# Will this change to a Trainium2 kernel pass its check?

The kernel runs 3 model parts in a row (gemma, jetmoe, whisper) on the 8 cores of one Trainium2 chip. It is written with Tile and Bass and kept as a source tree under src/, which a build step joins into one file. The check builds it, runs it in the instruction-level simulator with the race detector on, and compares the outputs with a reference. The source before the change passes.

## The change

~~~diff
--- a/src/common/base.py
+++ b/src/common/base.py
@@ -7,6 +7,7 @@
 PE, DVE, ACT, POOL, SP = ENGINE.PE, ENGINE.DVE, ENGINE.Activation, ENGINE.Pool, ENGINE.SP
 P = 128
 N_CORES = 8
+DIE = 4
 ALL = [list(range(N_CORES))]
 EIGHT = ("core_a", "core_b", "hbm")
 PAIRS = ("core_a", "core_b")
--- a/src/common/exchange.py
+++ b/src/common/exchange.py
@@ -1,6 +1,6 @@
 import concourse.bass as bass
 from concourse.kernels.custom_comms import collective
-from src.common.base import ALL, ALU
+from src.common.base import ALL, ALU, DIE
 from src.common.peers import Peers
 RING = 51
 EVERY_ENGINE = 16
@@ -73,6 +73,26 @@
         every = [piece for parity in range(2) for _, pieces in moves(parity) for piece in pieces]
         self._sent(lane, EVERY_ENGINE, [src for _, src in every])
         self.announce((arrived, EVERY_ENGINE, [dst for dst, _ in every]))
+    def direct(self, flips, pieces, buffers, sources, announce=True):
+        arrived, lane, counts = self.arrivals.pop(0), self._lane(), set()
+        for arm, rank in self.peers.arms():
+            transfers, count = [], 0
+            for flip in flips:
+                to, mask = self.peers.reach(arm, rank ^ flip)
+                if flip < DIE:
+                    mine = sum(1 << e for e in range(DIE * flip, DIE * (flip + 1)))
+                    assert mask & mine == mine, (arm.logical, mask)
+                    mask = mine
+                transfers.append(self._transfer(to, mask, pieces(rank), arrived))
+                count += mask.bit_count()
+            self.cc.remote_dma_fused(transfers, local_sem=lane)
+            counts.add(count)
+        (count,) = counts
+        self._sent(lane, count, sources)
+        arrival = arrived, count, buffers
+        if announce:
+            self.announce(arrival)
+        return arrival
     def root(self, pieces, buffers, lane=True, own=False, wait=True):
         arrived, lane = self.arrivals.pop(0), self._lane(lane)
         if lane is not None:
--- a/src/gemma/mlp.py
+++ b/src/gemma/mlp.py
@@ -1,4 +1,4 @@
-from src.common.base import ACTF, ALU, N_CORES, P, SP, ts
+from src.common.base import ACTF, ALU, DIE, N_CORES, P, SP, ts
 from src.common.matmul import accumulate, accumulate_in_parts
 from src.gemma.config import COLS, D, KD, NG
 from src.gemma.norm import add_residual, scale, weigh
@@ -48,8 +48,8 @@
     k.ex_hid.gather(k.hid[t, g][:], k.hid_mine[n % len(k.hid_mine)][:])
 ORDER = [(g, r, j) for g in range(NG) for r in range(N_CORES) for j in range(3)]
 LAST_GROUP = (NG - 1) * N_CORES * 3
-SHARE_BEHIND, FINISH_BEHIND = 8, 60
-CUTS = ((LAST_GROUP,), (LAST_GROUP, LAST_GROUP + SHARE_BEHIND), (SHARE_BEHIND,), (SHARE_BEHIND, FINISH_BEHIND))
+SHARE_BEHIND, FINISH_BEHIND = 8, (36, 60)
+CUTS = ((LAST_GROUP,), (LAST_GROUP, LAST_GROUP + SHARE_BEHIND), (SHARE_BEHIND,), (SHARE_BEHIND, *FINISH_BEHIND))
 def down(k, t):
     y = k.bank("y2", [P, COLS], turn=t)
     pairs = [(k.hid[t, g][:, r, j, :], k.w_down[9 * r + 3 * g + j]) for g, r, j in ORDER]
@@ -57,9 +57,21 @@
     weigh(k, t, "z", y[:], k.g_m2[:], k.zg[t][:])
 def finish(k, t):
     add_residual(k, t, "z", k.y_mine[t][:], k.zg[t][:], k.x1[:, t, :])
-    k.ex_out.gather(k.y_all[t][:], k.y_mine[t][:])
+    spread(k, t, k.y_mine[t][:])
 def send_residual(k, t):
-    k.ex_out.gather(k.y_all[t][:], k.x1[:, t, :])
+    spread(k, t, k.x1[:, t, :])
+def spread(k, t, mine):
+    every = k.y_all[t][:]
+    pieces = lambda rank: [(every[:, rank, :], mine)]
+    k.ex_out.direct((DIE,), pieces, [every], [mine])
+    k.on_die[t] = k.ex_out.direct(range(DIE), pieces, [every], [mine], announce=False)
+def pass_on(k, t):
+    every = k.y_all[t][:]
+    passed = k.ex_out.direct(
+        range(1, DIE), lambda rank: [(every[:, rank ^ DIE, :], every[:, rank ^ DIE, :])], [every], [every], announce=False
+    )
+    k.ex_out.announce(k.on_die[t])
+    k.ex_out.announce(passed)
 def send_unscaled(k, t):
     k.ex_out.gather(k.zg_all[:], k.zg[t][:])
 def finish_here(k, t, first):
--- a/src/gemma/order.py
+++ b/src/gemma/order.py
@@ -10,7 +10,7 @@
 from src.gemma.config import COLS, D, KD, NG, NT
 from src.gemma.loads import load_attention, load_columns, load_down, load_first_group, load_gate_up
 from src.gemma.mlp import (
-    down, finish, finish_here, gate_up, gate_up_pipeline, send_hidden, send_residual, send_unscaled, store,
+    down, finish, finish_here, gate_up, gate_up_pipeline, pass_on, send_hidden, send_residual, send_unscaled, store,
 )
 from src.gemma.norm import make_gain, make_row_gain, share
 from src.gemma.oproj import mlp_input, mlp_scale, output_projection, residual
@@ -144,7 +144,8 @@
     k.y_all = [k.tile("w2", f"y{t}", [P, N_CORES, COLS], at=GEMMA_Y[0] - GEMMA["w2"][0] + t * 2 * D) for t in range(NT)]
     k.zg = [k.tile("wr", f"zg{t}", [P, COLS], F32) for t in range(NT - 1)] + [k.tile("wr", "zg3", [P, COLS])]
     k.zg_all = k.tile("wr", "zg_all", [P, N_CORES, COLS])
-    k.ex_out = Exchange(k.net, [tile[:] for tile in (*k.y_all, k.zg_all)], sends=5, lanes=5, stream="out")
+    k.ex_out = Exchange(k.net, [tile[:] for tile in (*k.y_all, k.zg_all)], sends=13, lanes=8, stream="out")
+    k.on_die = {}
     products = [down(k, t) for t in range(NT)]
     k.hidden_sent = next(products[0])
     run(products[1], 1)
@@ -152,23 +153,27 @@
     run(products[0])
     for t in (1, 2, 3):
         run(products[t], 1)
+        if t == 3:
+            k.ex_hid.settle()
+            k.ex.settle()
         share(k, t - 1, "z")
         if t == 2:
             send_residual(k, 3)
         if t == 3:
-            k.ex_hid.settle()
-            k.ex.settle()
+            pass_on(k, 3)
             finish(k, 0)
-            finish(k, 1)
-            k.ex_out.release(k.x1)
         yield
         if t == 3:
-            run(products[t], 1)
-            finish(k, 2)
+            for earlier in (1, 2):
+                run(products[t], 1)
+                pass_on(k, earlier - 1)
+                finish(k, earlier)
+            k.ex_out.release(k.x1)
         run(products[t])
     yield
     share(k, 3, "z")
     send_unscaled(k, 3)
+    pass_on(k, 2)
     yield
     yield from finish_here(k, 3, first)
     k.ex_hid.settle()
~~~

## Review

The change replaces the gathers of finish and send_residual in ex_out by direct sends and a later pass_on; send_unscaled keeps its gather. This look asks how Exchange in src/common/exchange.py sets lanes, arrivals, announcements and waits.

~~~text
$ cat -n src/common/exchange.py | sed -n '1,80p'
1	import concourse.bass as bass
2	from concourse.kernels.custom_comms import collective
3	from src.common.base import ALL, ALU
4	from src.common.peers import Peers
5	RING = 51
6	EVERY_ENGINE = 16
7	class Net:
8	    def __init__(self, tc):
9	        self.tc, self.nc, self.peers, self.opened = tc, tc.nc, Peers(tc), 0
10	    def block(self, buffers, slots, stream):
11	        n = slots if self.opened else RING
12	        self.opened += 1
13	        return self.tc.collective(replica_groups=ALL, shared_outs=list(buffers), sems=n, stream=stream)
14	class Exchange:
15	    def __init__(self, net, buffers, sends, lanes, stream=None, tally=False):
16	        self.tc, self.nc, self.peers = net.tc, net.nc, net.peers
17	        self.block = net.block(buffers, sends + lanes, stream)
18	        self.cc = self.block.__enter__()
19	        slots = list(self.cc.sems)[-(sends + lanes) :]
20	        self.arrivals, self.lanes, self.tally = slots[:sends], slots[sends:], tally
21	        self.unread = []
22	        self.to_root = []
23	        self.at_root = []
24	    def _lane(self, wanted=True):
25	        if not wanted:
26	            return None
27	        lane = self.lanes.pop(0)
28	        self.lanes.append(lane)
29	        while not self.tally and any(u[0] is lane for u in self.unread):
30	            self._settle_oldest()
31	        return lane
32	    def _close(self):
33	        if self.block is not None:
34	            self.block.__exit__(None, None, None)
35	            self.block = None
36	    def _sent(self, lane, count, sources):
37	        self._close()
38	        if lane is not None:
39	            self.unread.append((lane, count, sources))
40	    @property
41	    def last_send(self):
42	        return self.cc.last_trigger
43	    def everyone(self, dst, src, announce=True, lane=True, **pattern):
44	        arrived, lane = self.arrivals.pop(0), self._lane(lane)
45	        how = {} if lane is None else {"local_sem": lane}
46	        inc = self.cc.remote_dma_broadcast_einops(dst, src, remote_sem=arrived, **how, **pattern)
47	        self._sent(lane, self.nc.gpsimd.remote_dma_broadcast_local_sem_inc, [src])
48	        if announce:
49	            self.announce((arrived, inc, [dst]))
50	        return arrived, inc, [dst]
51	    def scatter(self, dst, src, pattern, **how):
52	        return self.everyone(dst, src, rearrange=pattern, **how)
53	    def gather(self, dst, src):
54	        free = " ".join("abcd"[: len(src.shape) - 1])
55	        return self.everyone(dst, src, repeat=f"R p {free} -> S p R {free}")
56	    def announce(self, arrival):
57	        sem, inc, buffers = arrival
58	        self.cc.wait_inc(sem, inc, acquire=buffers)
59	    def _transfer(self, to, mask, pieces, arrived):
60	        pieces = [([src], [bass.Dst(dst, rid=to.rid, pnc=to.pnc, write_sem=arrived.sem)]) for dst, src in pieces]
61	        return bass.RemoteDMATransfer(dma_engine_mask=mask, pieces=pieces, alu_op=bass.HOSTGEN_ALU_COPY)
62	    def pair(self, moves):
63	        arrived, lane = self.arrivals.pop(0), self._lane()
64	        share = EVERY_ENGINE // len(moves(0))
65	        for arm, rank in self.peers.arms():
66	            transfers = []
67	            for n, (flip, pieces) in enumerate(moves(rank % 2)):
68	                to, mask = self.peers.reach(arm, rank ^ flip)
69	                mine = sum(1 << e for e in range(n * share, (n + 1) * share))
70	                assert mask & mine == mine, (arm.logical, mask)
71	                transfers.append(self._transfer(to, mine, pieces, arrived))
72	            self.cc.remote_dma_fused(transfers, local_sem=lane)
73	        every = [piece for parity in range(2) for _, pieces in moves(parity) for piece in pieces]
74	        self._sent(lane, EVERY_ENGINE, [src for _, src in every])
75	        self.announce((arrived, EVERY_ENGINE, [dst for dst, _ in every]))
76	    def root(self, pieces, buffers, lane=True, own=False, wait=True):
77	        arrived, lane = self.arrivals.pop(0), self._lane(lane)
78	        if lane is not None:
79	            self.to_root.append((lane, [src for _, src in pieces(0)]))
80	        for arm, rank in self.peers.arms():
~~~

Exchange pops one arrival per send, rotates lanes and closes its collective block in _sent at the first send; announce then registers wait_inc with acquire buffers. This look asks how settle, _settle_oldest and release treat the unread sends.

~~~text
$ cat -n src/common/exchange.py | sed -n '76,150p'
76	    def root(self, pieces, buffers, lane=True, own=False, wait=True):
77	        arrived, lane = self.arrivals.pop(0), self._lane(lane)
78	        if lane is not None:
79	            self.to_root.append((lane, [src for _, src in pieces(0)]))
80	        for arm, rank in self.peers.arms():
81	            to, mask = self.peers.reach(arm, 0)
82	            if rank or own:
83	                how = {} if lane is None else {"local_sem": lane}
84	                self.cc.remote_dma_fused([self._transfer(to, mask, pieces(rank), arrived)], **how)
85	            if not rank and wait:
86	                self._wait_at_root(arrived, own, mask, buffers)
87	        self._close()
88	        if not wait:
89	            self.at_root.append((arrived, own))
90	    def _wait_at_root(self, arrived, own, mask, buffers):
91	        increments = self.peers.root_increments + own * mask.bit_count()
92	        self.cc.wait_inc(arrived, increments, acquire=list(buffers))
93	    def root_arrived(self, buffers):
94	        for arm, rank in self.peers.arms():
95	            mask = self.peers.reach(arm, 0)[1]
96	            sent = [s for s, (_, own) in zip(self.to_root, self.at_root) if rank or own]
97	            for lane in {id(lane): lane for lane, _ in sent}.values():
98	                sources = [sources for other, sources in sent if other is lane]
99	                count = len(sources) * mask.bit_count()
100	                self.cc.wait_inc(lane, count, acquire_for_writing=sum(sources, []), block_collective=True)
101	            for arrived, own in () if rank else self.at_root:
102	                self._wait_at_root(arrived, own, mask, buffers)
103	        self.at_root, self.to_root = [], []
104	    def _settle_oldest(self):
105	        lane, count, sources = self.unread.pop(0)
106	        self.cc.wait_inc(lane, count, acquire_for_writing=sources, block_collective=True)
107	    def release(self, tile):
108	        while any(src.tensor.name == tile[:].tensor.name for u in self.unread for src in u[2]):
109	            self._settle_oldest()
110	    def settle(self):
111	        if self.tally and self.unread:
112	            sources = [src for u in self.unread for src in u[2]]
113	            self.unread = [(self.unread[0][0], sum(u[1] for u in self.unread), sources)]
114	        while self.unread:
115	            self._settle_oldest()
116	def sum_over_cores(tc, part, total):
117	    collective(tc, "AllReduce", ALU.add, ALL, ins=[part], outs=[total])
118	def gather_over_cores(tc, part, every):
119	    collective(tc, "AllGather", ALU.bypass, ALL, ins=[part], outs=[every])
~~~

In exchange.py, pair asserts each mask and sums sixteen engines per send. This look asks what Peers.reach and Peers.arms return.

~~~text
$ cat -n src/common/peers.py | sed -n '1,80p'
1	from concourse.libnrt import ArmIdentity
2	from concourse.replica_groups import get_dma_mask_from_physical
3	from src.common.base import N_CORES, POOL
4	ARMS = 128
5	class Peers:
6	    def __init__(self, tc):
7	        self.tc = tc
8	        self.cores = [ArmIdentity(i, n=ARMS) for i in range(ARMS)]
9	        self.by_logical = {core.logical: core for core in self.cores}
10	        sums = {
11	            sum(self.reach(self.by_logical[chip + r], 0)[1].bit_count() for r in range(1, N_CORES))
12	            for chip in range(0, ARMS, N_CORES)
13	        }
14	        (self.root_increments,) = sums
15	    def arms(self, engines=(POOL,)):
16	        for arm in self.tc.SwitchCoreId(list(engines), n=ARMS):
17	            yield arm, arm.logical % N_CORES
18	    def registers(self, engine, queue, values):
19	        nc = self.tc.nc
20	        regs = {name: nc.alloc_register(engine=engine, name="core_" + name) for name in values}
21	        for _, rank in self.arms([engine]):
22	            for name, value in values.items():
23	                queue.reg_mov(regs[name], value(rank))
24	        most = {name: max(value(r) for r in range(N_CORES)) for name, value in values.items()}
25	        return {
26	            name: nc.snap(reg, engines=[engine], donate=True, min_val=0, max_val=most[name])
27	            for name, reg in regs.items()
28	        }
29	    def reach(self, arm, rank):
30	        to = self.by_logical[arm.logical - arm.logical % N_CORES + rank].pa
31	        return to, get_dma_mask_from_physical(arm.pa.phys, to.phys)
~~~

Without tally, settling waits on the lane for the same count passed to _sent, and reach returns a mask from get_dma_mask_from_physical. The settle calls are moved by the change in src/gemma/order.py. This look asks which order the build issues sends, settles and products in before the change.

~~~text
$ cat -n src/gemma/order.py | sed -n '105,184p'
105	    u = [gate_up(k, 0, t, t) for t in range(NT)]
106	    run(u[0], 1)
107	    share(k, 2, "x")
108	    mlp_input(k, 2)
109	    run(u[0], 1)
110	    residual(k, 3)
111	    play((u[0], 1), (s[0], 1))
112	    share(k, 3, "x")
113	    mlp_input(k, 3)
114	    play((u[1], 1), s[0], u[0], (u[1], 1), (s[1], 1), (u[1], 1), s[1], u[1], (u[2], 3), (s[2], 1))
115	    k.ex.settle()
116	    k.rows["z"] = k.tile("keep", "rows_z", [P, P], F32, at=XS_AT)
117	    k.ex_hid = Exchange(k.net, [tile[:] for tile in (*k.hid.values(), k.rows["z"])], sends=16, lanes=7, stream="hid")
118	    load_gate_up(k, 2, None)
119	    k.free("wo")
120	    load_down(k, [("wo", 8)])
121	    send_hidden(k, 0, 0, 0)
122	    send_hidden(k, 0, 1, 1)
123	    play((u[3], 1), s[2], u[2])
124	    send_hidden(k, 0, 2, 2)
125	    play((u[3], 1), (s[3], 1), (u[3], 1), s[3], u[3])
126	    send_hidden(k, 0, 3, 3)
127	    k.free("w0")
128	    load_down(k, [("w0", 21)])
129	def other_groups(k):
130	    for n in range(NT, NG * NT):
131	        g, t = divmod(n, NT)
132	        if n >= len(k.hid_mine):
133	            k.ex_hid.release(k.hid_mine[n % len(k.hid_mine)])
134	        gate_up_pipeline(k, g, t, n)
135	        send_hidden(k, g, t, n)
136	        if n == 7:
137	            k.free("w1")
138	            load_down(k, [("w1", 7)])
139	            yield
140	def output(k, first):
141	    k.free("w2", "wr")
142	    k.y_mine = [k.tile("w2", f"y_mine{t}", [P, COLS]) for t in range(NT - 1)]
143	    k.row["z"] = k.tile("w2", "row_z", [P, P], F32)
144	    k.y_all = [k.tile("w2", f"y{t}", [P, N_CORES, COLS], at=GEMMA_Y[0] - GEMMA["w2"][0] + t * 2 * D) for t in range(NT)]
145	    k.zg = [k.tile("wr", f"zg{t}", [P, COLS], F32) for t in range(NT - 1)] + [k.tile("wr", "zg3", [P, COLS])]
146	    k.zg_all = k.tile("wr", "zg_all", [P, N_CORES, COLS])
147	    k.ex_out = Exchange(k.net, [tile[:] for tile in (*k.y_all, k.zg_all)], sends=5, lanes=5, stream="out")
148	    products = [down(k, t) for t in range(NT)]
149	    k.hidden_sent = next(products[0])
150	    run(products[1], 1)
151	    yield
152	    run(products[0])
153	    for t in (1, 2, 3):
154	        run(products[t], 1)
155	        share(k, t - 1, "z")
156	        if t == 2:
157	            send_residual(k, 3)
158	        if t == 3:
159	            k.ex_hid.settle()
160	            k.ex.settle()
161	            finish(k, 0)
162	            finish(k, 1)
163	            k.ex_out.release(k.x1)
164	        yield
165	        if t == 3:
166	            run(products[t], 1)
167	            finish(k, 2)
168	        run(products[t])
169	    yield
170	    share(k, 3, "z")
171	    send_unscaled(k, 3)
172	    yield
173	    yield from finish_here(k, 3, first)
174	    k.ex_hid.settle()
175	    k.ex_out.settle()
176	def handed(k):
177	    return Handed([tile[:].rearrange("p r c -> p (r c)") for tile in k.y_all])
~~~

The settle lines are in order.py; CUTS and the new spread functions are in mlp.py. This look asks how down yields between parts, and what finish_here and store read.

~~~text
$ cat -n src/gemma/mlp.py | sed -n '28,105p'
28	    pe, dve, act = range(3)
29	    read = [*(k.w_all[name, g] for name in names), *k.w_rest.values(), k.h_main[t], k.h_rest[t]]
30	    r2 = k.r2[:, t : t + 1, :].to_broadcast([P, 3, P])
31	    with k.sections.counted(f"gate_up{n}", "step", 3) as s:
32	        multiplied = []
33	        for name in names:
34	            for j in range(3):
35	                last = accumulate(nc, ps[name][:, j, :], operands(k, name, g, t, j))
36	            multiplied.append(s.mark(last, pe, read if multiplied else ()))
37	        s.wait(nc.vector, multiplied[0])
38	        scaled_gate = nc.vector.tensor_tensor(out=gate[:], in0=ps["w_gate"][:], in1=r2, op=ALU.mult)
39	        s.wait(nc.scalar, s.mark(scaled_gate, dve, [ps["w_gate"]]))
40	        activation = nc.scalar.activation(out=gelu[:], in_=gate[:], func=ACTF.Gelu_apprx_tanh)
41	        activated = s.mark(activation, act, [gate])
42	        s.wait(nc.vector, multiplied[1])
43	        scaled_up = nc.vector.tensor_tensor(out=up[:], in0=ps["w_up"][:], in1=r2, op=ALU.mult)
44	        s.wait(nc.vector, activated, s.mark(scaled_up, dve, [ps["w_up"], k.r2]))
45	        hidden = nc.vector.tensor_tensor(out=h[:], in0=gelu[:], in1=up[:], op=ALU.mult)
46	        s.mark(hidden, dve, [gelu, up, h])
47	def send_hidden(k, g, t, n):
48	    k.ex_hid.gather(k.hid[t, g][:], k.hid_mine[n % len(k.hid_mine)][:])
49	ORDER = [(g, r, j) for g in range(NG) for r in range(N_CORES) for j in range(3)]
50	LAST_GROUP = (NG - 1) * N_CORES * 3
51	SHARE_BEHIND, FINISH_BEHIND = 8, 60
52	CUTS = ((LAST_GROUP,), (LAST_GROUP, LAST_GROUP + SHARE_BEHIND), (SHARE_BEHIND,), (SHARE_BEHIND, FINISH_BEHIND))
53	def down(k, t):
54	    y = k.bank("y2", [P, COLS], turn=t)
55	    pairs = [(k.hid[t, g][:, r, j, :], k.w_down[9 * r + 3 * g + j]) for g, r, j in ORDER]
56	    yield from accumulate_in_parts(k.nc, y[:], pairs, CUTS[t])
57	    weigh(k, t, "z", y[:], k.g_m2[:], k.zg[t][:])
58	def finish(k, t):
59	    add_residual(k, t, "z", k.y_mine[t][:], k.zg[t][:], k.x1[:, t, :])
60	    k.ex_out.gather(k.y_all[t][:], k.y_mine[t][:])
61	def send_residual(k, t):
62	    k.ex_out.gather(k.y_all[t][:], k.x1[:, t, :])
63	def send_unscaled(k, t):
64	    k.ex_out.gather(k.zg_all[:], k.zg[t][:])
65	def finish_here(k, t, first):
66	    y, zg = (tile[:].rearrange("p r c -> p (r c)") for tile in (k.y_all[t], k.zg_all))
67	    r = scale(k, t, "z")
68	    for cols in (slice(0, first), slice(first, D)):
69	        k.nc.vector.scalar_tensor_tensor(
70	            out=y[:, cols], in0=zg[:, cols], scalar=r, in1=y[:, cols], op0=ALU.mult, op1=ALU.add
71	        )
72	        yield
73	def store(k, t):
74	    for _, rank in k.net.peers.arms([SP]):
75	        if not rank:
76	            k.stream.store([(k.out[ts(t, P), :], k.y_all[t][:].rearrange("p r c -> p (r c)"))])
~~~

The output section in src/gemma/order.py lines 152 to 175 settles ex_hid and ex before finish. The change moves that ahead of share(k, 2, z). This look asks which Exchange share sends through and what add_residual and scale read.

~~~text
$ cat -n src/gemma/norm.py | sed -n '1,80p'
1	from src.common.base import ALU, F32, P
2	from src.common.matmul import spread_row
3	from src.common.norms import rsqrt_of_shares, share_column, square_sum
4	from src.gemma.config import COLS, EPS, ROOT_D
5	def make_gain(k, name, raw, shape):
6	    gain = k.tile("keep", name, shape, F32)
7	    k.nc.vector.tensor_scalar_add(gain[:], raw, 1.0)
8	    return gain
9	def make_row_gain(k, name, i):
10	    ps = k.bank("gain", [P, COLS], turn=i)
11	    spread_row(k.nc, ps[:], k.g2_raw[:, i, :], k.const)
12	    return make_gain(k, name, ps[:], [P, COLS])
13	def own_squares(k, values, total):
14	    square_sum(k.nc, k.junk[:, 0 : values.shape[1]], values, total, scale=ROOT_D)
15	def share(k, t, n):
16	    i, exchange = "yxz".index(n), k.ex_hid if n == "z" else k.ex
17	    rows = k.rows[n][32 * t : 32 * t + 8, :]
18	    row = k.row[n][32 * t : 32 * t + 1, :]
19	    k.last_row = share_column(k, exchange, k.shares[t][:, i : i + 1], row, rows, f"row_{n}", turn=t)
20	def scale(k, t, n):
21	    eight, i = slice(32 * t, 32 * t + 8), "yxz".index(n)
22	    r = k.r[t][:, 2 * i : 2 * i + 2]
23	    return rsqrt_of_shares(k, k.rows[n][eight, :], k.const.ones32[eight, 0:1], r, EPS, f"sum_{n}", turn=t)
24	def weigh(k, t, n, y, gain, out):
25	    i = "yxz".index(n)
26	    own_squares(k, y, k.shares[t][:, i : i + 1])
27	    k.nc.vector.tensor_tensor(out=out, in0=y, in1=gain, op=ALU.mult)
28	def add_residual(k, t, n, out, y, x):
29	    k.nc.vector.scalar_tensor_tensor(out=out, in0=y, scalar=scale(k, t, n), in1=x, op0=ALU.mult, op1=ALU.add)
~~~

Share takes ex_hid for z, so the moved ex.settle loses no z send; share(k, 2, z) now sends after the ex_hid settle, and line 174 settles again. The engines behind one mask are still open, as is the count the block's wait expects. This look asks where the collective context defines wait_inc.

~~~text
$ grep -rnE 'def (wait_inc|remote_dma_fused|remote_dma_broadcast_einops|last_trigger|collective|_flush|__exit__|__enter__)|block_collective' lib/concourse
(library or docs, not printed)
~~~

The grep pointed to tile.py lines 655 to 734 for pool waits and the signature of wait_inc. What does acquire mean there?

~~~text
$ cat -n lib/concourse/tile.py | sed -n '669,748p'
(library or docs, not printed)
~~~

According to the docstring of wait_inc in tile.py, when acquire= lists buffers filled by the sends of peers, this core's accesses to them traced later, reads as well as writes, are held until the announced arrivals are in. Hazards: readers traced before pass_on, ring slot overlap from 21 slots, mask assertion, lane counts, y_mine order. Who resumes output and who stores or reads the handed tiles?

~~~text
$ grep -rnE 'output\(|handed|store\(|Handed|other_groups|hidden_sent|last_row|last_send|finish_here|Net\(|\.net\b|collective\(|gather_over|sum_over' src
src/jetmoe/fallback.py:7:from src.common.exchange import gather_over_cores, sum_over_cores
src/jetmoe/fallback.py:50:    gather_over_cores(k.tc, own[:, :], every[:, :])
src/jetmoe/fallback.py:112:    sum_over_cores(tc, part[:, :], total[:, :])
src/jetmoe/order.py:4:from src.common.handover import Handed
src/jetmoe/order.py:37:def receive(k, handed):
src/jetmoe/order.py:38:    k.x = handed.columns(D)
src/jetmoe/order.py:77:    k.ex = Exchange(k.net, remote, sends=3 + len(BATCHES) + 2, lanes=len(BATCHES) + 1)
src/jetmoe/order.py:108:    k.rows_sent = k.ex.last_send
src/jetmoe/order.py:126:    k.ex_root = Exchange(k.net, [k.y[:]], sends=len(BATCHES) * TB, lanes=len(BATCHES), stream="root")
src/jetmoe/order.py:132:    return [lambda _, b=b: store(k, b) for b in range(TB)]
src/jetmoe/order.py:133:def handed(k):
src/jetmoe/order.py:134:    return Handed([k.x_next[:]])
src/jetmoe/loads.py:23:    for _, rank in k.net.peers.arms():
src/jetmoe/combine.py:35:def store(k, b):
src/jetmoe/combine.py:36:    for _, rank in k.net.peers.arms([SP]):
src/jetmoe/combine.py:38:            k.stream.store([(k.out[ts(b, P), :], k.y[:, b, :])])
src/whisper/mlp.py:111:def gather_output(k):
src/whisper/mlp.py:120:    k.stream.store([(out[:, 640:], flat[:, 640:])], queue=nc.scalar)
src/whisper/mlp.py:121:    k.stream.store([(out[:, 0:640], flat[:, 0:640])])
src/whisper/order.py:49:    k.ex = Exchange(k.net, [tile[:] for tile in k.remote], sends=20, lanes=1, tally=True)
src/whisper/order.py:57:def connect(k, handed):
src/whisper/order.py:58:    (x,) = handed.columns(D)
src/whisper/order.py:102:def self_output(k):
src/whisper/order.py:160:def cross_output(k, stores):
src/whisper/order.py:177:    gather_output(k)
src/whisper/project.py:56:    k.mark[name + "s"] = k.ex.last_send
src/whisper/plan.py:17:    for name, value in k.net.peers.registers(PE, k.nc.tensor, values).items():
src/schedule.py:15:        whisper.self_output(w)
src/schedule.py:18:        whisper.cross_output(w, stores=lambda: jetmoe.collected(j))
src/schedule.py:20:    mlp, tail = gemma.other_groups(g), gemma.output(g, first=jetmoe.D)
src/schedule.py:26:    jetmoe.prefetch(j, after=g.hidden_sent)
src/schedule.py:27:    jetmoe.receive(j, gemma.handed(g))
src/schedule.py:43:        gemma.store(g, t)
src/schedule.py:54:    whisper.connect(w, jetmoe.handed(j))
src/gemma/norm.py:19:    k.last_row = share_column(k, exchange, k.shares[t][:, i : i + 1], row, rows, f"row_{n}", turn=t)
src/gemma/mlp.py:65:def finish_here(k, t, first):
src/gemma/mlp.py:73:def store(k, t):
src/gemma/mlp.py:74:    for _, rank in k.net.peers.arms([SP]):
src/gemma/mlp.py:76:            k.stream.store([(k.out[ts(t, P), :], k.y_all[t][:].rearrange("p r c -> p (r c)"))])
src/gemma/order.py:4:from src.common.handover import Handed
(63 lines in all)
~~~

The schedule in src/schedule.py resumes gemma.output, receives its tiles at line 27 and stores them at line 43. What is traced at each yield of output, relative to every reader of y_all?

~~~text
$ cat -n src/schedule.py | sed -n '1,70p'
1	from src.common.steps import run
2	from src.gemma import order as gemma
3	from src.jetmoe import order as jetmoe
4	from src.whisper import order as whisper
5	def run_layers(program):
6	    with program.tc.manual_schedule():
7	        g, j, w = gemma.Gemma(program), jetmoe.Jetmoe(program), whisper.Whisper(program)
8	        gemma.attention(g)
9	        gemma.first_group(g)
10	        gemma_to_jetmoe(g, j)
11	        jetmoe.before_routed(j)
12	        jetmoe.routed(j)
13	        jetmoe_to_whisper(j, w)
14	        whisper.self_attention(w)
15	        whisper.self_output(w)
16	        whisper.cross_attention(w)
17	        whisper.cross_mixing(w)
18	        whisper.cross_output(w, stores=lambda: jetmoe.collected(j))
19	def gemma_to_jetmoe(g, j):
20	    mlp, tail = gemma.other_groups(g), gemma.output(g, first=jetmoe.D)
21	    run(mlp, 1)
22	    jetmoe.begin(j)
23	    run(mlp)
24	    jetmoe.route(j, 0)
25	    run(tail, 1)
26	    jetmoe.prefetch(j, after=g.hidden_sent)
27	    jetmoe.receive(j, gemma.handed(g))
28	    for t in range(3):
29	        run(tail, 1)
30	        if t == 0:
31	            jetmoe.load_routed(j, 1)
32	        else:
33	            jetmoe.route(j, t)
34	    run(tail, 1)
35	    jetmoe.tile_ahead(j, 0, between=lambda: run(tail, 1))
36	    jetmoe.tile_ahead(j, 1)
37	    run(tail, 1)
38	    jetmoe.load_routed(j, 2, after=g.last_sum)
39	    jetmoe.last_tiles(j)
40	    run(tail)
41	    jetmoe.connect(j)
42	    for t in range(4):
43	        gemma.store(g, t)
44	    jetmoe.load_shared_down(j)
45	    jetmoe.load_routed(j, 3)
46	def jetmoe_to_whisper(j, w):
47	    head, tail = whisper.prepare(w), jetmoe.combine(j)
48	    run(head, 1)
49	    run(tail, 1)
50	    head.send(j.rows_sent)
51	    run(tail)
52	    run(head)
53	    jetmoe.fallback(j)
54	    whisper.connect(w, jetmoe.handed(j))
55	    jetmoe.open_root(j)
56	    w.drips += jetmoe.collections(j)
~~~

The schedule hands gemma tiles to jetmoe through handed.columns, and jetmoe/order.py line 77 opens another Exchange. Where does jetmoe read the handed tiles?

~~~text
$ cat -n src/jetmoe/order.py | sed -n '20,99p'
20	)
21	from src.jetmoe.plan import place_tiles
22	from src.jetmoe.route import make_constants, pick_mine, route_counts, route_positions, routing_products
23	from src.jetmoe.routed import gate_section, up_section, up_start_section
24	from src.jetmoe.shared import shared_activate, shared_gather_send, shared_products, shared_rows_exchange, shared_turn
25	class Jetmoe(Layer):
26	    def __init__(self, program):
27	        super().__init__(program, "jetmoe", Space(program.arena, "jetmoe", JETMOE, {}))
28	def begin(k):
29	    place_tiles(k)
30	    load_small(k)
31	    load_shared(k)
32	    make_constants(k)
33	def prefetch(k, after):
34	    load_routed(k, 0, after)
35	    k.nc.scalar.preload_act_table(ACTF.Silu)
36	    make_zeros(k, "late")
37	def receive(k, handed):
38	    k.x = handed.columns(D)
39	def route(k, step):
40	    if step == 0:
41	        route_counts(k)
42	        owned_mask(k)
43	        owner_totals(k)
44	        overflow_limits(k)
45	    elif step == 1:
46	        routing_products(k)
47	        route_positions(k)
48	        window_starts(k)
49	        overflow_counts(k)
50	        owned_positions(k)
51	        pick_mine(k)
52	        weigh_rows(k)
53	    else:
54	        overflow_flag(k)
55	        weigh_turn(k)
56	        load_slots_in_use(k)
57	def tile_ahead(k, b, between=lambda: None):
58	    transpose_half(k, b, 0, "vector")
59	    between()
60	    transpose_half(k, b, 1, "scalar")
61	    gather_tile(k, b)
62	def last_tiles(k):
63	    sum_squares(k, 0)
64	    gather_tile(k, 2)
65	    transpose_half(k, 2, 0, "vector")
66	    transpose_half(k, 2, 1, "scalar")
67	    sum_squares(k, 1)
68	    norm_scales(k, 0)
69	    gather_tile(k, 3)
70	    for b in (2, 3):
71	        sum_squares(k, b)
72	    for h in range(2):
73	        transpose_half(k, 3, h, "vector")
74	    norm_scales(k, 1)
75	def connect(k):
76	    remote = [k.hs_all[:], k.sx[0:OWN, :], k.x_next[:], *(tile[:] for tile in k.y_recv)]
77	    k.ex = Exchange(k.net, remote, sends=3 + len(BATCHES) + 2, lanes=len(BATCHES) + 1)
78	def before_routed(k):
79	    shared_products(k, 0)
80	    hs = [shared_activate(k, 0)]
81	    shared_products(k, 1)
82	    slot_scales_prepare(k)
83	    slot_scales(k)
84	    hs.append(shared_activate(k, 1))
85	    evacuate_gathered(k, (ND - 1,))
86	    shared_products(k, 2)
87	    shared_turn(k, 0, hs[0])
88	    evacuate_gathered(k, range(0, 4))
89	    shared_turn(k, 1, hs[1])
90	    hs.append(shared_activate(k, 2))
91	    evacuate_gathered(k, range(4, BLOCKS_BEFORE))
92	    shared_products(k, 3)
93	    shared_turn(k, 2, hs[2])
94	def routed(k):
95	    p = k.pipe
96	    keep_own_rows(k)
97	    gate_section(k, p)
98	    sent = shared_gather_send(k)
99	    load_window_starts(k)
~~~

In the schedule the readers of y0 to y3 at lines 35 to 39 follow pass_on of each tile, and lane reuse settles send 3 at send 11. The masks of flips 2 and 3 stay open.

## Verdict

1. The change replaces each gather into y_all by a cross-die send, an on-die send and a later relay of the die partner's slot; the three sends cover all eight slots, ranks r^4, r^0..3 and r^4^1..3.
2. Relay source: direct announces the cross-die arrival with acquire=[every], so the relay that reads every[rank^4] is ordered behind it (tile.py 739 to 742). Each relay follows its cross send in program order on each core, so no cycle of waits appears.
3. Counts: four disjoint masks of four engines give 16, relay 12, each send having its own arrival slot; 8 spread sends, 4 relays and 1 unscaled send make 13.
4. Readers: schedule.py lines 35 to 39 trace the transposes and gathers of each y tile after the pass_on of that same tile, so its deferred announcements precede them.
5. Lane reuse: with 8 lanes, send 11 settles send 3, the relay that reads y3, before finish_here overwrites y3. Sends 1 and 2 from x1 are settled at sends 9 and 10.
6. The moved settles: share(k, 2, "z") uses ex_hid, which is settled again after finish_here.
7. Open: the mask assertion for flips 2 and 3, equal cross-die counts, ring slots of later blocks, and jetmoe writes over x1 before its later release. The likely result is a pass.

Forecast: passes.

## The check

~~~text
tile_stack_gemma_jetmoe_whisper.py: 50 modules, 3146 lines
Relative error of output 0 in the simulator: 7.891e-03
Relative error of output 1 in the simulator: 8.938e-03
Relative error of output 2 in the simulator: 1.003e-02
1 passed
~~~

## What the pass rests on

The check printed 1 passed, with errors of 7.891e-03 to 1.003e-02, so the relay reads, counts and masks held in that run. Does the relay's safety rest on the cross-die arrival being announced ahead of it, when only that announcement moves behind the relay?

In spread, direct announces the cross-die arrival with acquire of y_all[t], so the later relay in pass_on, which reads the slot of rank ^ DIE out of y_all[t], waits until the partner's data has landed. The patch announces that same arrival, with its count, behind the relay instead. Readers of y_all[t] on this core stay covered, but the relay's read of the slot has no wait on the partner's write, so the race detector should report a data race between the two.

~~~diff
--- a/src/gemma/mlp.py
+++ b/src/gemma/mlp.py
@@ -63,13 +63,14 @@
 def spread(k, t, mine):
     every = k.y_all[t][:]
     pieces = lambda rank: [(every[:, rank, :], mine)]
-    k.ex_out.direct((DIE,), pieces, [every], [mine])
+    k.on_die[t, "across"] = k.ex_out.direct((DIE,), pieces, [every], [mine], announce=False)
     k.on_die[t] = k.ex_out.direct(range(DIE), pieces, [every], [mine], announce=False)
 def pass_on(k, t):
     every = k.y_all[t][:]
     passed = k.ex_out.direct(
         range(1, DIE), lambda rank: [(every[:, rank ^ DIE, :], every[:, rank ^ DIE, :])], [every], [every], announce=False
     )
+    k.ex_out.announce(k.on_die[t, "across"])
     k.ex_out.announce(k.on_die[t])
     k.ex_out.announce(passed)
 def send_unscaled(k, t):
~~~

The build should succeed and the run should fail with a data race, RaceCondition, on a y tile of gemma: the relay's read against the die partner's incoming write. The first tile named is likely y3.

~~~text
tile_stack_gemma_jetmoe_whisper.py: 50 modules, 3147 lines
E   concourse.bass_interp.WorkerFailure: Worker process crashed during simulation: 1 (exit code 1), 3 (exit code 1), 5 (exit code 1), 6 (exit code 1), 7 (exit code 1), 8 (exit code 1)
E   Worker 1 raised RuntimeError: Attempt to read data for sbuf tensor gemma_y3_3539 (id: 248) accessed memory that's potentially conflicting with
E     - gemma_w_up2_2095 (debug: Some(OpDebugInfo(OpDebugInfoData { op_name: None, tensorizer_id: None, filename: Some("tile_stack_gemma_jetmoe_whisper.py"), lineno: Some(45), bass_funcname: Some("common_arena__Arena.place"), kernel_name: Some("test_tile_stack_gemma_jetmoe_whisper:timed_kernel"), 
E    [len(self.mem_ids) = 420]
E   caused by RuntimeError: in instruction I-4149: OpDebugInfo(OpDebugInfoData { op_name: None, tensorizer_id: None, filename: Some("tile_stack_gemma_jetmoe_whisper.py"), lineno: Some(327), bass_funcname: Some("common_exchange__Exchange.direct"), kernel_name: Some("test_tile_stack_gemma_jetmoe_whisper:timed_kernel"), 
E   (The other workers' errors are in this exception's `raised`, and on stderr.)
1 failed
~~~

## Why

In src/gemma/mlp.py, spread sends the cross-die piece of y_all[t] through direct, which announces its arrival with acquire on y_all[t] before pass_on traces the relay that reads the slot of rank ^ DIE. With that order the check passed; with only that announcement moved behind the relay, worker 1 failed in Exchange.direct reading gemma_y3. The runs do not isolate the engine masks, the lanes or the moved settles. The patch's forecast slipped at the kind of failure: it named a RaceCondition, but the printed error says that the read met bytes potentially conflicting with gemma_w_up2. In these runs, a relay traced ahead of the announcement of the arrival it reads failed, while the versions that announced y_all arrivals ahead of the reads of those bytes passed.

Read before the verdict: src/common/exchange.py:1-80, src/common/exchange.py:76-150, src/common/peers.py:1-80, src/gemma/order.py:105-184, src/gemma/mlp.py:28-105, src/gemma/norm.py:1-80, lib/concourse/tile.py:669-748, src/schedule.py:1-70, src/jetmoe/order.py:20-99.
